# Will this change to a Trainium2 kernel pass its check?

The kernel runs 3 model parts in a row (internvit, dcn, santa) on the 8 cores of one Trainium2 chip. It is written with Tile and Bass and kept as a source tree under src/, which a build step joins into one file. The check builds it, runs it in the instruction-level simulator with the race detector on, and compares the outputs with a reference. The source before the change passes.

## The change

~~~diff
--- a/src/common/rows.py
+++ b/src/common/rows.py
@@ -75,11 +75,11 @@
             for c in range(chunks):
                 turn(env, ps[64 * d : 64 * d + 64, c, :], src[:, c, :])
         return ps[:].rearrange("p c d -> p (c d)")
-    def store(self, env, out, cuts):
+    def store(self, env, out, cuts, slots=slice(None)):
         for first, n, row in cuts:
             to = out[row : row + CORES * n, :].rearrange("(q d i) f -> d i q f", d=2, i=n)
             for i in blocks(n):
                 for d in (0, 1):
                     at = 64 * d + first
-                    env.nc.sync.dma_start(out=to[d][i], in_=env.sb[self.name][at + i.start : at + i.stop, :, :])
+                    env.nc.sync.dma_start(out=to[d][i, slots], in_=env.sb[self.name][at + i.start : at + i.stop, slots, :])
 
--- a/src/dcn/flow.py
+++ b/src/dcn/flow.py
@@ -10,19 +10,22 @@
     env.exchange.scatter(sb["dcn_hid1r"][:], sb["dcn_hid1"][:])
     first.cross(env, ring)
     env.exchange.scatter(sb["dcn_x1r"][:], sb["dcn_x1"][:])
+    back.finish_second(env)
     y0 = results.FirstHalfOfY0(env)
-    for q in range(3):
+    for q in (0, 1):
         y0.turn()
         y0.copy(q)
     return y0
-def tokens(env):
+def tokens(env, y0):
     ring, norm = env.banks.ring("dcn"), Norm(env, env.banks.ring("dcn_small"))
     env.stream.enter("dcn_deep2", depth=8, behind="third left")
     rest.deep2(env, ring)
     env.stream.enter("dcn_cross1", depth=8, upto="sa_wdown_4")
+    results.rows_of_y0s_second_half(env)
+    y0.store((0, 1))
     rest.cross1(env, ring, norm)
     deep = rest.deep3(env, ring, {0: [norm.statistics, norm.gain]})
     norm.inverse(MINE)
     norm.scale(MINE)
-    return norm, deep, back.total_second(env)
+    return norm, deep
 
--- a/src/internvit/back.py
+++ b/src/internvit/back.py
@@ -29,9 +29,7 @@
     env.exchange.gather(env.sb["dcn_xT"][:], env.sb["iv_yT0"][:], "R p c t -> S p R c t")
     mlp.down(env, 1, banks)
     send_part(env, 1)
-    warm.keep(env, banks[2], 2, env.sb["iv_hid1_0"][:])
-def total_second(env):
-    return finish.total(env, 1, env.banks.ring("y0_1"))
-def finish_second(env, ps):
-    finish.scale(env, 1, ps)
+    warm.keep(env, banks[2], 5, env.sb["iv_hid1_0"][:])
+def finish_second(env):
+    finish.scale(env, 1, finish.total(env, 1, env.banks.ring("y0_1")))
 
--- a/src/internvit/front.py
+++ b/src/internvit/front.py
@@ -88,7 +88,7 @@
     send_mix(env, 1)
     warm.keep(env, env.banks.ids("iv_warm")[0], 6, env.sb["iv_mixT"][:, 0])
     fold.bias(env, units)
-    warm.keep(env, env.banks.ids("iv_warm")[0], 9, env.sb["iv_mixT"][:, 0])
+    warm.keep(env, env.banks.ids("iv_warm")[0], 13, env.sb["iv_mixT"][:, 0])
     for step in folds:
         step()
 
--- a/src/internvit/plan.py
+++ b/src/internvit/plan.py
@@ -11,8 +11,8 @@
     "iv_mlp": (0, 1, 2, 3, 4, 5),
     "iv_small": (6, 7),
     "iv_second": (6, 7, 4),
-    "y0_0": (6, 7, 0, 1),
-    "y0_1": (0,),
+    "y0_0": (6, 4, 0, 1),
+    "y0_1": (7,),
 }
 def halves(name, shape, dtype, first, last):
     return [Buf(f"{name}{b}", shape, dtype, first[b], last[b]) for b in (0, 1)]
@@ -47,11 +47,11 @@
             Buf(f"iv_k{h}", [128, 1024], BF16, "load", "iv_proj0"),
             Buf(f"iv_max{h}", [128, 4, 65], BF16, "load", "iv_proj0"),
         ]
-    proj, up, down, finish = (("iv_proj0", "iv_proj1"), ("iv_up0", "iv_up1"), ("iv_down0", "iv_down1"), ("iv_finish0", "iv_finish1"))
+    proj, up, down, finish = (("iv_proj0", "iv_proj1"), ("iv_up0", "iv_up1"), ("iv_down0", "iv_down1"), ("iv_finish0", "dcn_first"))
     normed = ("iv_proj0", "iv_down0")
     out += halves("iv_mixr", [128, 8, 64], BF16, ("iv_values", "iv_values"), ("iv_proj0", "iv_up0"))
     out += halves("iv_xb", [128, 8, 64], F32, ("iv_attend0", "iv_attend0"), normed)
-    out += halves("iv_xbb", [128, 8, 64], F32, ("iv_attend0", "iv_attend0"), ("iv_finish0", "sa_norm"))
+    out += halves("iv_xbb", [128, 8, 64], F32, ("iv_attend0", "iv_attend0"), ("iv_finish0", "dcn_first"))
     out += halves("iv_x1", [128, 8, 64], BF16, proj, normed)
     out += halves("iv_c", [128, 8, 64], BF16, proj, normed)
     out += halves("iv_sq", [128, 8, 64], BF16, proj, normed)
@@ -62,6 +62,6 @@
         out += [Buf(f"iv_hid{b}_{m}", [128, 512], BF16, up[b], down[b]) for b in (0, 1)]
     out += halves("iv_part", [128, 8, 8, 64], BF16, down, ("iv_up1", "dcn_deep2"))
     out += halves("iv_recv", [128, 8, 512], BF16, ("iv_proj1", "iv_up1"), finish)
-    out += [Buf("iv_yT0", [128, 8, 64], BF16, "iv_finish0", "dcn_deep2"), Buf("iv_yT1", [128, 8, 64], BF16, "sa_norm", "sa_norm")]
+    out += [Buf("iv_yT0", [128, 8, 64], BF16, "iv_finish0", "dcn_deep2"), Buf("iv_yT1", [128, 8, 64], BF16, "dcn_first", "dcn_cross1")]
     return out
 
--- a/src/results.py
+++ b/src/results.py
@@ -6,7 +6,7 @@
 Y0 = (PairedRows("y0_0", 1024), PairedRows("y0_1", 1024))
 Y1, Y2 = SplitRows("y1", 1024), (Rows("y2", 0, 512), Rows("y2", 64, 512))
 def buffers():
-    out = [Y0[0].landing("dcn_first", "sa_finish"), Y0[1].landing("sa_norm", "sa_finish"), Y0[1].own("sa_norm", "sa_up")]
+    out = [Y0[0].landing("dcn_first", "sa_finish"), Y0[1].landing("dcn_deep2", "sa_finish"), Y0[1].own("dcn_deep2", "sa_norm")]
     for rows in (Y1, Y2[0]):
         out += [rows.landing("sa_norm", "sa_finish"), rows.own("sa_norm", "sa_finish")]
     return out
@@ -21,11 +21,12 @@
         self.turned.append(Y0[0].turn(self.env, self.ring, [xT[:, 2 * q + d] for d in (0, 1)]))
     def copy(self, q):
         self.env.nc.scalar.copy(self.env.sb["y0_0"][:, q, :], self.turned[q])
-    def store(self, after):
+    def store(self, slots):
         for _, rank in arms(self.env.tc, (ENG.SP,)):
             if rank == 0:
-                self.env.nc.sync.keepalive_nop([self.env.nc.sync.lower_ap(self.env.sb[n][:]) for n in after])
-                Y0[0].store(self.env, self.env.outs[0], CUTS[0])
+                if 0 in slots:
+                    Y0[1].store(self.env, self.env.outs[0], CUTS[1])
+                Y0[0].store(self.env, self.env.outs[0], CUTS[0], slice(slots[0], slots[-1] + 1))
 def clear_y2(env):
     for yT in ("sa_yT0", "sa_yT1"):
         env.nc.gpsimd.memset(env.sb[yT][:, :, PAIR:], 0.0)
@@ -36,14 +37,14 @@
 def send_y1(env, y1):
     env.nc.vector.tensor_copy(Y1.slots(env)[0], y1)
     send(env, Y1)
-def turn_second_half_of_y0(env):
+def rows_of_y0s_second_half(env):
     copy_twice(env, Y0[1], Y0[1].turn(env, env.banks.ring("y0_1"), [env.sb["iv_yT1"]]), env.nc.scalar.copy)
+    send(env, Y0[1])
 def send(env, rows):
     env.exchange.send_to_zero(rows.slots(env), rows.whole(env), rows.mine(env))
-def store_rows(env):
+def store_y1(env):
     for _, rank in arms(env.tc, (ENG.SP,)):
         if rank == 0:
-            Y0[1].store(env, env.outs[0], CUTS[1])
             Y1.store(env, env.outs[1], CUTS[0])
 def send_y2(env, half):
     rows = Y2[half]
--- a/src/santa/flow.py
+++ b/src/santa/flow.py
@@ -4,7 +4,7 @@
 from src.internvit import back
 from src.santa import finish, mlp, norm
 from src.santa.config import MINE, OTHERS
-def tokens(env, y0, dcn, deep, total):
+def tokens(env, y0, dcn, deep):
     norm.prepare(env)
     halves = [(slice(4 * g, 4 * g + 4), ps) for g, ps in enumerate(deep)]
     for chunks, ps in halves:
@@ -13,26 +13,28 @@
     env.exchange.gather(env.sb["sa_hall"][:], env.sb["sa_x"][:], "R p c t -> S p R c t")
     env.stream.enter("sa_norm", depth=8, after=["sa_hall"])
     statistics = norm.Statistics(env, env.banks.ring("sa_small"))
+    y0.turn()
     statistics.mean()
-    back.finish_second(env, total)
     y0.turn()
     statistics.variance()
     statistics.send()
-    y0.copy(3)
-    results.turn_second_half_of_y0(env)
+    spread = norm.Spread(env)
     for others in OTHERS:
         dcn.inverse(others)
+    for i, others in enumerate(OTHERS):
         dcn.scale(others)
         for chunks, ps in halves:
             dcn.join(others, chunks, ps)
+        if i == 0:
+            spread.combine()
+    y0.copy(2)
+    y0.copy(3)
+    y0.store((2, 3))
     results.clear_y2(env)
-    y0.store(["sa_hall"])
-def perceptron(env):
+    return spread
+def perceptron(env, spread):
     sb, banks = env.sb, env.banks.ids("sa_up")
-    results.send(env, results.Y0[1])
     warm.keep(env, env.banks.ids("sa_warm")[0], 10, sb["sa_wup_0"][:, 0, 0:512])
-    spread = norm.Spread(env)
-    spread.combine()
     env.tables.use(GELU)
     first = mlp.FirstUnits(env, banks[:3])
     spread.spread(env.banks.ring("sa_spread"))
@@ -40,7 +42,7 @@
     first.finish()
     results.send_y1(env, y1)
     mlp.up(env, banks[3:] + banks[:3], range(3, 8))
-    results.store_rows(env)
+    results.store_y1(env)
     for half in (0, 1):
         mlp.down(env, half, env.banks.ids("sa_down"))
         env.exchange.scatter(sb[f"sa_recv{half}"][:], sb[f"sa_part{half}"][:].rearrange("p s n t -> p s (n t)"))
--- a/src/schedule.py
+++ b/src/schedule.py
@@ -20,7 +20,7 @@
 from src.santa import plan as sa_plan
 from src.santa import weights as sa_weights
 STAGES = ["load", "iv_norm", "iv_values", "iv_attend0", "iv_proj0", "iv_proj1", "iv_up0", "iv_down0"]
-STAGES += ["iv_up1", "iv_finish0", "iv_down1", "dcn_first", "dcn_deep2", "dcn_cross1", "dcn_deep3", "iv_finish1", "dcn_join"]
+STAGES += ["iv_up1", "iv_finish0", "iv_down1", "dcn_first", "dcn_deep2", "dcn_cross1", "dcn_deep3", "dcn_join"]
 STAGES += ["sa_norm", "sa_up", "sa_down", "sa_finish"]
 def run(tc, ins, outs):
     with ExitStack() as stack:
@@ -61,8 +61,8 @@
         back.second_half(env)
         y0 = dcn_flow.columns(env)
     env.order.mark("third left", env.exchange.left)
-    with meet([sb[n][:] for n in ("dcn_hid2s", "dcn_statsr", "sa_hall", "sa_statsr")], 4, "fourth"):
-        sa_flow.tokens(env, y0, *dcn_flow.tokens(env))
-    with meet([sb[n][:] for n in (results.Y0[1].name, results.Y1.name, "sa_recv0", "sa_recv1", results.Y2[0].name)], 6, "fifth"):
-        sa_flow.perceptron(env)
+    with meet([sb[n][:] for n in ("dcn_hid2s", results.Y0[1].name, "dcn_statsr", "sa_hall", "sa_statsr")], 5, "fourth"):
+        spread = sa_flow.tokens(env, y0, *dcn_flow.tokens(env, y0))
+    with meet([sb[n][:] for n in (results.Y1.name, "sa_recv0", "sa_recv1", results.Y2[0].name)], 5, "fifth"):
+        sa_flow.perceptron(env, spread)
 
~~~

## Review

The diff removes the stage iv_finish1 from STAGES in src/schedule.py and moves the y0_1 exchange from the fifth meeting to the fourth. The question for src/schedule.py is how stages, meetings, banks and the arena are set up, and which helper files decide them.

~~~text
$ cat -n src/schedule.py | sed -n '1,70p'
1	from contextlib import ExitStack
2	from src import results
3	from src.common import consts, vectors
4	from src.common.arena import Arena
5	from src.common.banks import Banks
6	from src.common.env import Env
7	from src.common.kinds import ENG, PSUM
8	from src.common.tables import LN_EXP
9	from src.dcn import config as dcn_config
10	from src.dcn import first as dcn_first
11	from src.dcn import flow as dcn_flow
12	from src.dcn import plan as dcn_plan
13	from src.dcn import weights as dcn_weights
14	from src.internvit import back, front, qkv
15	from src.internvit import config as iv_config
16	from src.internvit import plan as iv_plan
17	from src.internvit import weights as iv_weights
18	from src.santa import config as sa_config
19	from src.santa import flow as sa_flow
20	from src.santa import plan as sa_plan
21	from src.santa import weights as sa_weights
22	STAGES = ["load", "iv_norm", "iv_values", "iv_attend0", "iv_proj0", "iv_proj1", "iv_up0", "iv_down0"]
23	STAGES += ["iv_up1", "iv_finish0", "iv_down1", "dcn_first", "dcn_deep2", "dcn_cross1", "dcn_deep3", "iv_finish1", "dcn_join"]
24	STAGES += ["sa_norm", "sa_up", "sa_down", "sa_finish"]
25	def run(tc, ins, outs):
26	    with ExitStack() as stack:
27	        pool = stack.enter_context(tc.tile_pool(name="arena", bufs=1))
28	        psum = stack.enter_context(tc.tile_pool(name="banks", bufs=1, space=PSUM))
29	        weights = iv_weights.weights(ins) + dcn_weights.weights(ins) + sa_weights.weights(ins)
30	        bufs = consts.buffers(STAGES[0], STAGES[-1]) + vectors.buffers(STAGES[0], STAGES[-1])
31	        bufs += iv_plan.buffers() + dcn_plan.buffers() + sa_plan.buffers() + results.buffers()
32	        bufs += [b for w in weights for b in w.buffers()]
33	        env = Env(tc, ins, outs, Arena(pool, STAGES, bufs), Banks(psum, iv_plan.BANKS, dcn_plan.BANKS, sa_plan.BANKS))
34	        env.stream.add(iv_weights.first_loads(ins), weights)
35	        stack.enter_context(tc.manual_schedule(engines={ENG.PE, ENG.Activation, ENG.DVE, ENG.Pool, ENG.SP}))
36	        setup(env)
37	        layers(env)
38	def setup(env):
39	    env.tables.use(LN_EXP)
40	    env.rank.on(env.nc.scalar)
41	    env.stream.enter("load", depth=8, upto="dcn_wc1_15")
42	    iv_weights.early_vectors(env)
43	    qkv.prepare(env)
44	    for page, prefix, names in (
45	        (0, "internvit", iv_config.VECTORS),
46	        (0, "dcn", dcn_config.VECTORS),
47	        (1, "dcn", dcn_config.MORE_VECTORS),
48	        (1, "santa", sa_config.VECTORS),
49	    ):
50	        for v in names:
51	            env.vectors.load(page, f"{prefix}_{v}", env.ins[f"{prefix}_{v}"][:], env.nc.gpsimd)
52	def layers(env):
53	    sb, meet = env.sb, env.exchange.open
54	    units, steps = front.keys_and_values(env)
55	    with meet([sb[n][:] for n in ("iv_mixr0", "iv_mixr1", "iv_h2all0")], 3, "first"):
56	        folds = [lambda: dcn_first.fold(env, "dcn_wd1"), lambda: dcn_first.fold(env, "dcn_wc0"), lambda: dcn_first.bias_plus_one(env)]
57	        front.attention(env, units, steps, folds)
58	    with meet([sb[n][:] for n in ("iv_h2all1", "iv_recv0")], 2, "second"):
59	        back.first_half(env)
60	    with meet([sb[n][:] for n in ("dcn_xT", "iv_recv1", "dcn_hid1r", "dcn_x1r")], 4, "third"):
61	        back.second_half(env)
62	        y0 = dcn_flow.columns(env)
63	    env.order.mark("third left", env.exchange.left)
64	    with meet([sb[n][:] for n in ("dcn_hid2s", "dcn_statsr", "sa_hall", "sa_statsr")], 4, "fourth"):
65	        sa_flow.tokens(env, y0, *dcn_flow.tokens(env))
66	    with meet([sb[n][:] for n in (results.Y0[1].name, results.Y1.name, "sa_recv0", "sa_recv1", results.Y2[0].name)], 6, "fifth"):
67	        sa_flow.perceptron(env)
~~~

Those lines showed that Arena takes STAGES and all buffers, that Banks takes three plans, and that meetings open through env.exchange.open. This grep asks which lines over src/ still name iv_finish1, which lines give bank numbers or rings, and where env.exchange.open is defined.

~~~text
$ grep -rnE 'iv_finish1|\.ring\(|\.ids\(|"(sa|dcn|y0|iv)_[a-z0-9_]+": ?\([0-9]|class (Spread|Arena|Banks|Exchange|Order|Stream)|def (open|send_to_zero)\b' src
src/internvit/front.py:22:    turns, mms = env.banks.ring("iv_turned"), env.banks.ring("iv_qkv")
src/internvit/front.py:23:    warm.keep(env, env.banks.ids("iv_warm")[0], 14, env.sb["iv_x1"][:, 0:512])
src/internvit/front.py:25:    units.plain = env.banks.ring("iv_early_scores")
src/internvit/front.py:61:        units.plain = env.banks.ring("iv_scores")
src/internvit/front.py:89:    warm.keep(env, env.banks.ids("iv_warm")[0], 6, env.sb["iv_mixT"][:, 0])
src/internvit/front.py:91:    warm.keep(env, env.banks.ids("iv_warm")[0], 9, env.sb["iv_mixT"][:, 0])
src/internvit/plan.py:4:    "iv_warm": (0,),
src/internvit/plan.py:5:    "iv_turned": (4, 5, 6, 7),
src/internvit/plan.py:6:    "iv_qkv": (2, 3),
src/internvit/plan.py:7:    "iv_early_scores": (0, 1),
src/internvit/plan.py:8:    "iv_scores": (0, 1, 2, 3),
src/internvit/plan.py:9:    "iv_shifted": (4, 5),
src/internvit/plan.py:10:    "iv_mixed": (6, 7),
src/internvit/plan.py:11:    "iv_mlp": (0, 1, 2, 3, 4, 5),
src/internvit/plan.py:12:    "iv_small": (6, 7),
src/internvit/plan.py:13:    "iv_second": (6, 7, 4),
src/internvit/plan.py:14:    "y0_0": (6, 7, 0, 1),
src/internvit/plan.py:15:    "y0_1": (0,),
src/internvit/plan.py:50:    proj, up, down, finish = (("iv_proj0", "iv_proj1"), ("iv_up0", "iv_up1"), ("iv_down0", "iv_down1"), ("iv_finish0", "iv_finish1"))
src/internvit/scores.py:16:        self.plain, self.shifted, self.mixed = (env.banks.ring(f"iv_{use}") for use in ("scores", "shifted", "mixed"))
src/internvit/back.py:8:    banks = env.banks.ids("iv_mlp")
src/internvit/back.py:9:    second, up = Project(env, 1, env.banks.ring("iv_second")), mlp.Up(env, 0, banks)
src/internvit/back.py:25:    banks = env.banks.ids("iv_mlp")
src/internvit/back.py:28:    finish.scale(env, 0, finish.total(env, 0, env.banks.ring("iv_small")))
src/internvit/back.py:34:    return finish.total(env, 1, env.banks.ring("y0_1"))
src/schedule.py:23:STAGES += ["iv_up1", "iv_finish0", "iv_down1", "dcn_first", "dcn_deep2", "dcn_cross1", "dcn_deep3", "iv_finish1", "dcn_join"]
src/dcn/flow.py:7:    ring, sb = env.banks.ring("dcn"), env.sb
src/dcn/flow.py:19:    ring, norm = env.banks.ring("dcn"), Norm(env, env.banks.ring("dcn_small"))
src/dcn/plan.py:3:BANKS = {"dcn": (0, 1, 2, 3, 4, 5), "dcn_small": (6, 7), "y1": (3,)}
src/common/arena.py:52:class Arena:
src/common/banks.py:3:class Banks:
src/common/stream.py:18:class Stream:
src/common/order.py:3:class Order:
src/common/exchange.py:4:class Exchange:
src/common/exchange.py:8:    def open(self, landing, transfers, stream):
src/common/exchange.py:37:    def send_to_zero(self, slots, whole, mine):
src/results.py:18:        self.env, self.ring, self.turned = env, env.banks.ring("y0_0"), []
src/results.py:33:    ps = Y1.turn(env, env.banks.ring("y1"), env.sb["dcn_y1"])
src/results.py:40:    copy_twice(env, Y0[1], Y0[1].turn(env, env.banks.ring("y0_1"), [env.sb["iv_yT1"]]), env.nc.scalar.copy)
src/results.py:50:    copy_twice(env, rows, rows.turn(env, env.banks.ring("y2"), env.sb[f"sa_yT{half}"]), env.nc.vector.tensor_copy)
(50 lines in all)
~~~

In the part of the list printed, iv_finish1 stands in src/internvit/plan.py line 50 and src/schedule.py line 23; classes Arena and Exchange lie in src/common. The list was cut at 40 of its 50 lines. The question for src/common/arena.py, from the buffer lifetimes in the diff, is how a tile's place is chosen and whether a neighbour's end stage includes the same stage.

~~~text
$ cat -n src/common/arena.py | sed -n '1,80p'
1	import random
2	from src.common.kinds import size_of
3	ALIGN = 64
4	SMALL = 2048
5	PROLOGUE = 3
6	LIMIT = 207 * 1024
7	class Buf:
8	    def __init__(self, name, shape, dtype, first, last, need=None, early=None):
9	        self.name, self.shape, self.dtype, self.first, self.last = name, list(shape), dtype, first, last
10	        self.need, self.early = need, early
11	    def bytes(self):
12	        n = size_of(self.dtype)
13	        for d in self.shape[1:]:
14	            n *= d
15	        return -(-n // ALIGN) * ALIGN
16	class Plan:
17	    def __init__(self, bufs, stages, seed):
18	        self.at = {s: i for i, s in enumerate(stages)}
19	        self.stages = stages
20	        self.placed, self.offset, self.born = [], {}, {}
21	        fixed, rng = [b for b in bufs if b.first is not None], random.Random(seed)
22	        rng.shuffle(fixed)
23	        weight = {b.name: b.bytes() * rng.uniform(1, 8) for b in fixed}
24	        fixed.sort(key=lambda b: (self.at[b.last] < PROLOGUE, -weight[b.name]))
25	        fits = all(self.put(b, self.at[b.first]) for b in fixed)
26	        born, self.lateness = 0, 0 if fits else float("inf")
27	        for b in bufs if fits else ():
28	            if b.first is None:
29	                tries = range(max(born, self.at[b.early]), self.at[b.need] + 1)
30	                born = next((s for s in tries if self.put(b, s)), len(stages))
31	                self.lateness += born * b.bytes() if born < len(stages) else float("inf")
32	    def put(self, b, born):
33	        last, n = self.at[b.last], b.bytes()
34	        assert born <= last, b.name
35	        busy = sorted((o, o + m) for o, m, lo, hi in self.placed if lo <= last and born <= hi)
36	        gaps, end = [], 0
37	        for o, e in busy + [(LIMIT, LIMIT)]:
38	            if o - end >= n:
39	                gaps.append((end, o))
40	            end = max(end, e)
41	        if not gaps:
42	            return False
43	        small = n < SMALL and b.first is not None
44	        spot = gaps[-1][1] - n if small else gaps[0][0] if b.first is None else min(gaps, key=lambda g: g[1] - g[0])[0]
45	        self.placed.append((spot, n, born, last))
46	        self.offset[b.name], self.born[b.name] = spot, self.stages[born]
47	        return True
48	def best_plan(bufs, stages, tries=200):
49	    plan = min((Plan(bufs, stages, seed) for seed in range(tries)), key=lambda p: p.lateness)
50	    assert plan.lateness < float("inf"), "arena: no plan fits"
51	    return plan
52	class Arena:
53	    def __init__(self, pool, stages, bufs):
54	        self.pool = pool
55	        self.bufs = {b.name: b for b in bufs}
56	        assert len(self.bufs) == len(bufs), "two buffers of one name"
57	        self.plan = best_plan(bufs, stages)
58	        self.tiles = {}
59	    def __getitem__(self, name):
60	        if name not in self.tiles:
61	            b = self.bufs[name]
62	            self.tiles[name] = self.pool.tile(b.shape, b.dtype, name=name, tag=name, offset=self.plan.offset[name])
63	        return self.tiles[name]
~~~

Exchange is defined in src/common/exchange.py line 4, with open at line 8 and send_to_zero at line 37. The question for that file, from the two meetings whose lists and counts the diff changes, is what the list and the number mean, which semaphores are counted, and who waits.

~~~text
$ cat -n src/common/exchange.py | sed -n '1,70p'
1	from contextlib import contextmanager
2	from src.common.rank import CORES, GROUP
3	from src.common.routes import Route, arms
4	class Exchange:
5	    def __init__(self, tc):
6	        self.tc, self.cc, self.left = tc, None, None
7	    @contextmanager
8	    def open(self, landing, transfers, stream):
9	        with self.tc.collective(replica_groups=GROUP, shared_outs=landing, sems=transfers + 1, stream=stream) as self.cc:
10	            self.used, self.sources, self.counted = 0, [], 0
11	            yield
12	            assert self.used == transfers, (self.used, transfers)
13	            if len(self.sources) > self.counted:
14	                self.leave()
15	    def leave(self):
16	        new, self.counted = self.sources[self.counted :], len(self.sources)
17	        inc = len(new) * self.tc.nc.gpsimd.remote_dma_broadcast_local_sem_inc
18	        self.left = self.cc.wait_inc(self.cc.sems[0], inc, acquire_for_writing=new, block_collective=True)
19	    def next_sem(self):
20	        self.used += 1
21	        return self.cc.sems[self.used]
22	    def _broadcast(self, out, mine, **form):
23	        sem = self.next_sem()
24	        inc = self.cc.remote_dma_broadcast_einops(out, mine, remote_sem=sem, local_sem=self.cc.sems[0], **form)
25	        self.sources.append(mine)
26	        self.cc.wait_inc(sem, inc, acquire=[out])
27	    def gather(self, out, mine, pattern="R p f -> S p R f"):
28	        self._broadcast(out, mine, repeat=pattern)
29	    def scatter(self, out, mine, pattern="R p S f -> S p R f"):
30	        self._broadcast(out, mine, rearrange=pattern)
31	    def swap(self, landing, mine, slots=False):
32	        sem = self.next_sem()
33	        for arm, rank in arms(self.tc):
34	            to, out = Route(arm, rank ^ 1), landing[:, rank % 2, :] if slots else landing
35	            self.cc.remote_dma(out, mine, remote_sem=sem, pid=to.pid, routing_id=to.routing_id, dma_engine_mask=to.engines)
36	            self.cc.wait_inc(sem, Route(arm, rank, rank ^ 1).engines.bit_count(), acquire=[landing])
37	    def send_to_zero(self, slots, whole, mine):
38	        sem = self.next_sem()
39	        for arm, rank in arms(self.tc):
40	            to = Route(arm, 0)
41	            if rank:
42	                self.cc.remote_dma(slots[rank], mine, remote_sem=sem, pid=to.pid, routing_id=to.routing_id, dma_engine_mask=to.engines)
43	            else:
44	                arrivals = sum(Route(arm, 0, sender).engines.bit_count() for sender in range(1, CORES))
45	                self.cc.wait_inc(sem, arrivals, acquire=[whole])
~~~

src/common/arena.py lines 33 to 46 let a tile own its bytes from its first to its last stage inclusive, and src/common/exchange.py counts transfers and waits acquire on landings; send_to_zero adds no source. The hazards are banks 0, 1, 4 and 7 held by y0 turns, the lifetimes of iv_xbb1, iv_recv1, iv_yT1 and of Spread's tiles, and SP blocking. The question for src/santa/plan.py, from Spread and sa_small in the diff, is which banks and stages it gives.

~~~text
$ cat -n src/santa/plan.py | sed -n '1,50p'
1	from src.common.arena import Buf
2	from src.common.kinds import BF16, F32
3	BANKS = {"sa_warm": (7,), "sa_up": (6, 1, 2, 4, 5, 0, 3), "sa_spread": (7,), "sa_down": (0, 1, 2, 3, 4, 5), "sa_small": (6, 7), "sa_total": (6, 7), "y2": (4, 5)}
4	def buffers():
5	    out = [Buf(f"sa_hid_{m}", [128, 192], BF16, "sa_up", "sa_down") for m in range(8)]
6	    out += [Buf(f"sa_pre_{m}", [128, 4, 48], F32, "sa_up", "sa_up") for m in range(8)]
7	    for half in (0, 1):
8	        out += [
9	            Buf(f"sa_part{half}", [128, 8, 4, 48], BF16, "sa_down", "sa_finish"),
10	            Buf(f"sa_recv{half}", [128, 8, 192], BF16, "sa_norm", "sa_finish"),
11	            Buf(f"sa_yT{half}", [128, 4, 64], BF16, "sa_norm", "sa_finish"),
12	        ]
13	    return out + [
14	        Buf("sa_x", [128, 8, 50], BF16, "dcn_deep3", "sa_finish"),
15	        Buf("sa_hall", [128, 8, 8, 50], BF16, "dcn_deep2", "sa_up"),
16	        Buf("sa_c", [128, 8, 48], BF16, "sa_norm", "sa_norm"),
17	        Buf("sa_sq", [128, 8, 48], BF16, "sa_norm", "sa_norm"),
18	        Buf("sa_stats", [1, 2, 48], F32, "sa_norm", "sa_finish"),
19	        Buf("sa_statsr", [1, 8, 2, 48], F32, "dcn_deep2", "sa_up"),
20	        Buf("sa_scratch", [1, 2, 4, 48], F32, "sa_up", "sa_up"),
21	        Buf("sa_rows", [1, 2, 4, 48], F32, "sa_up", "sa_up"),
22	        Buf("sa_rows_parts", [1, 2, 2, 4, 48], BF16, "sa_up", "sa_up"),
23	        Buf("sa_total", [128, 4, 48], F32, "sa_up", "sa_up"),
24	        Buf("sa_inv", [128, 4, 48], F32, "sa_up", "sa_up"),
25	        Buf("sa_coef", [128, 8, 2], F32, "sa_up", "sa_up"),
26	    ]
~~~

Exchange counts transfers, so fourth needs five and fifth five sends. The question from the diff's moved Spread constructor and combine is what src/santa/norm.py reads, writes and allocates there.

~~~text
$ grep -rnE '\S' src/santa/norm.py
1:from src.common import halves
2:from src.common.kinds import repeat
3:from src.dcn.norm import sides
4:from src.santa.config import EPS, HALF, MINE, OWN, PAIR
5:def tokens(env, chunks=slice(None)):
6:    return sides(env.sb["dcn_y1"][:])[:, chunks, :, MINE]
7:def prepare(env):
8:    for i, name in enumerate(("g_m", "b_m")):
9:        env.nc.vector.tensor_copy(env.sb["sa_x"][:, :, PAIR + i], env.vectors.cols(f"santa_{name}"))
10:def gain(env, chunks):
11:    g = repeat(repeat(env.vectors.cols("santa_g_m")[:, chunks], 2, 2), 3, OWN)
12:    out = env.sb["sa_x"][:, chunks, 0:PAIR].rearrange("p m (s t) -> p m s t", s=2)
13:    env.nc.vector.tensor_mul(out, tokens(env, chunks), g)
14:class Statistics:
15:    def __init__(self, env, ring):
16:        self.env, self.nc, self.sb = env, env.nc, env.sb
17:        self.means, self.squares = (ring.next([128, 2, OWN]) for _ in range(2))
18:        self.weights = env.consts.mean[HALF * 128][:]
19:    def mean(self):
20:        x, c, sq = tokens(self.env), self.sb["sa_c"][:], self.sb["sa_sq"][:]
21:        for m in range(HALF):
22:            self.nc.tensor.matmul(self.means[:], self.weights, x[:, m], start=m == 0, stop=m == HALF - 1)
23:        self.nc.vector.tensor_sub(c.rearrange("p m (s t) -> p m s t", s=2), x, repeat(self.means[:], 1, HALF))
24:        self.nc.vector.tensor_mul(sq, c, c)
25:    def variance(self):
26:        stats = self.sb["sa_stats"]
27:        for m in range(HALF):
28:            out = self.squares[:].rearrange("p s t -> p (s t)")
29:            self.nc.tensor.matmul(out, self.weights, self.sb["sa_sq"][:, m, :], start=m == 0, stop=m == HALF - 1)
30:        for i, ps in enumerate((self.means, self.squares)):
31:            self.nc.scalar.copy(stats[:, i, :], ps[0:1].rearrange("p s t -> p (s t)"))
32:    def send(self):
33:        self.env.exchange.gather(self.sb["sa_statsr"][:], self.sb["sa_stats"][:], "R p k t -> S p R k t")
34:class Spread:
35:    def __init__(self, env):
36:        self.env, self.nc, self.sb = env, env.nc, env.sb
37:        self.rows, self.parts = self.sb["sa_rows"], self.sb["sa_rows_parts"]
38:    def combine(self):
39:        mine, other = (self.sb["sa_statsr"][:, h::2].rearrange("p q k t -> p k q t") for h in (0, 1))
40:        halves.combine(self.env, self.rows[:, 0], self.rows[:, 1], self.sb["sa_scratch"][:], mine, other, EPS)
(50 lines in all)
~~~

src/santa/plan.py lines 20 to 22 begin sa_scratch, sa_rows and sa_rows_parts at sa_up, while src/santa/norm.py now takes them during sa_norm: line 37 before the first pass of dcn.scale, combine (lines 38 to 40) between two passes; the diff leaves those lines alone. The question for src/dcn/norm.py, whose sides norm.py imports, is which tiles dcn.inverse, scale and join read in the second pass.

~~~text
$ cat -n src/dcn/norm.py | sed -n '1,75p'
1	from src.common import halves
2	from src.common.kinds import ACT, ALU, repeat
3	from src.common.tokens import OWN
4	from src.dcn.config import CHUNKS, EPS
5	MINE = CHUNKS // 2
6	FIRST = MINE // 2
7	def sides(ap):
8	    dims = " ".join("abc"[: len(ap.shape) - 2])
9	    return ap.rearrange(f"p {dims} (s t) -> p {dims} s t", t=OWN)
10	class Norm:
11	    def __init__(self, env, ring):
12	        self.env, self.nc, self.sb = env, env.nc, env.sb
13	        self.means, self.squares = ring.next([128, 2, 2 * OWN]), ring.next([128, 2 * OWN])
14	        self.c, self.sq = self.sb["dcn_c"], self.sb["dcn_sq"]
15	    def product(self, ps, chunks):
16	        z = self.sb["dcn_z"][:, : chunks.stop - chunks.start]
17	        self.nc.vector.tensor_mul(z, ps[:], self.sb["dcn_pair"][:, chunks].rearrange("p m s t -> p m (s t)"))
18	        return z
19	    def first(self, ps):
20	        z = self.product(ps, slice(0, FIRST))
21	        self.nc.vector.tensor_add(self.sb["dcn_x2"][:], z, self.sb["dcn_x1own"][:, :FIRST])
22	    def pivot(self):
23	        nc, sb, pivot, out = self.nc, self.sb, self.sb["dcn_pivot"], self.means[:, 0, :]
24	        for m in range(FIRST):
25	            nc.tensor.matmul(out, self.env.consts.mean[FIRST * 128][:], sb["dcn_x2"][:, m, :], start=m == 0, stop=m == FIRST - 1)
26	        nc.scalar.copy(pivot[:], out)
27	        nc.vector.tensor_sub(sb["dcn_x1p"][:], sb["dcn_x1own"][:, FIRST:], repeat(pivot[:], 1, MINE - FIRST))
28	    def rest(self, ps, chunks):
29	        z = self.product(ps, chunks)
30	        self.nc.vector.tensor_add(self.c[:, chunks], z, self.sb["dcn_x1p"][:, chunks.start - FIRST : chunks.stop - FIRST])
31	        self.square(chunks)
32	    def center_first(self):
33	        self.nc.vector.tensor_sub(self.c[:, :FIRST], self.sb["dcn_x2"][:], repeat(self.sb["dcn_pivot"][:], 1, FIRST))
34	        self.square(slice(0, FIRST))
35	    def square(self, chunks):
36	        self.nc.scalar.activation(self.sq[:, chunks], self.c[:, chunks], ACT.Square)
37	    def statistics(self):
38	        nc, sb, weights = self.nc, self.sb, self.env.consts.mean[MINE * 128][:]
39	        mean, stats, ss = self.means[:, 1, :], sb["dcn_stats"], sb["dcn_ss"]
40	        for m in range(FIRST, MINE):
41	            if m == FIRST + 2:
42	                self._squares(range(0, m), weights)
43	            nc.tensor.matmul(mean, weights, self.c[:, m, :], start=m == FIRST, stop=m == MINE - 1)
44	        self._squares(range(FIRST + 2, MINE), weights)
45	        nc.vector.tensor_add(stats[:, 0, :], mean, sb["dcn_pivot"][:])
46	        nc.scalar.activation(ss[:], mean, ACT.Square)
47	        nc.vector.tensor_sub(stats[:, 1, :], self.squares[:], ss[:])
48	        self.env.exchange.swap(sb["dcn_statsr"][:], stats[:])
49	    def _squares(self, chunks, weights):
50	        for m in chunks:
51	            self.nc.tensor.matmul(self.squares[:], weights, self.sq[:, m, :], start=m == 0, stop=m == MINE - 1)
52	    def gain(self):
53	        g = self.env.vectors.spread("dcn_g_n", 2 * OWN)
54	        self.nc.vector.tensor_mul(self.c[:], self.c[:], g)
55	    def inverse(self, tokens):
56	        view = lambda name: sides(self.sb[name][:])
57	        mine, other, scratch = (view(n)[:, :, :, tokens] for n in ("dcn_stats", "dcn_statsr", "dcn_scratch"))
58	        total, pivot = view("dcn_total")[:, :, tokens], view("dcn_pivot")[:, :, tokens]
59	        halves.combine(self.env, view("dcn_inv")[:, :, tokens], total, scratch, mine, other, EPS)
60	        self.nc.vector.scalar_tensor_tensor(total, total, 0.5, pivot, ALU.mult, ALU.subtract)
61	    def scale(self, tokens):
62	        mean, inv = (sides(self.sb[f"dcn_{n}"][:])[:, :, tokens] for n in ("total", "inv"))
63	        c, t, u = (sides(self.sb[f"dcn_{n}"][:])[:, :, :, tokens] for n in "ctu")
64	        g = repeat(repeat(self.env.vectors.cols("dcn_g_n"), 2, 2), 3, len(range(OWN)[tokens]))
65	        self.nc.vector.tensor_mul(u, repeat(mean, 1, MINE), g)
66	        self.nc.vector.tensor_sub(t, c, u)
67	        self.nc.vector.tensor_mul(u, t, repeat(inv, 1, MINE))
68	    def join(self, tokens, chunks, deep):
69	        u, y1 = (sides(self.sb[name][:])[:, chunks, :, tokens] for name in ("dcn_u", "dcn_y1"))
70	        self.nc.vector.tensor_add(y1, u, sides(deep[:])[:, :, :, tokens])
~~~

The three sa_up tiles are used one stage early, so another tile may still own their bytes. The question for src/dcn/plan.py, reached from dcn.scale and dcn.join in the changed loop, is which dcn tiles end at sa_norm or before, and their sizes.

~~~text
$ cat -n src/dcn/plan.py | sed -n '1,45p'
1	from src.common.arena import Buf
2	from src.common.kinds import BF16, F32
3	BANKS = {"dcn": (0, 1, 2, 3, 4, 5), "dcn_small": (6, 7), "y1": (3,)}
4	def buffers():
5	    return [
6	        Buf("dcn_bc0p1", [128, 2], F32, "load", "dcn_first"),
7	        Buf("dcn_xT", [128, 8, 8, 64], BF16, "iv_up1", "sa_norm"),
8	        Buf("dcn_own", [128, 2, 8, 64], BF16, "dcn_first", "dcn_first"),
9	        Buf("dcn_hid1", [128, 8, 256], BF16, "dcn_first", "dcn_deep2"),
10	        Buf("dcn_hid1r", [128, 8, 256], BF16, "iv_up1", "dcn_deep2"),
11	        Buf("dcn_x1", [128, 8, 256], BF16, "dcn_first", "dcn_deep2"),
12	        Buf("dcn_x1r", [128, 8, 256], BF16, "iv_up1", "dcn_cross1"),
13	        Buf("dcn_pair", [128, 8, 2, 64], BF16, "dcn_first", "dcn_cross1"),
14	        Buf("dcn_x1own", [128, 8, 128], BF16, "dcn_cross1", "dcn_cross1"),
15	        Buf("dcn_z", [128, 4, 128], F32, "dcn_cross1", "dcn_cross1"),
16	        Buf("dcn_x2", [128, 4, 128], BF16, "dcn_cross1", "dcn_cross1"),
17	        Buf("dcn_pivot", [128, 128], F32, "dcn_cross1", "sa_norm"),
18	        Buf("dcn_x1p", [128, 4, 128], F32, "dcn_cross1", "dcn_cross1"),
19	        Buf("dcn_c", [128, 8, 128], BF16, "dcn_cross1", "sa_norm"),
20	        Buf("dcn_sq", [128, 8, 128], BF16, "dcn_cross1", "dcn_deep3"),
21	        Buf("dcn_ss", [128, 128], F32, "dcn_deep3", "dcn_deep3"),
22	        Buf("dcn_stats", [128, 2, 128], F32, "dcn_deep3", "sa_norm"),
23	        Buf("dcn_statsr", [128, 2, 128], F32, "dcn_deep2", "sa_norm"),
24	        Buf("dcn_hid2", [128, 512], BF16, "dcn_deep2", "sa_norm"),
25	        Buf("dcn_hid2s", [128, 2, 512], BF16, "dcn_deep2", "dcn_deep3"),
26	        Buf("dcn_scratch", [128, 2, 128], F32, "dcn_deep3", "sa_norm"),
27	        Buf("dcn_total", [128, 128], F32, "dcn_deep3", "sa_norm"),
28	        Buf("dcn_inv", [128, 128], F32, "dcn_deep3", "sa_norm"),
29	        Buf("dcn_t", [128, 8, 128], F32, "dcn_deep3", "sa_norm"),
30	        Buf("dcn_u", [128, 8, 128], F32, "dcn_deep3", "sa_norm"),
31	        Buf("dcn_y1", [128, 8, 128], BF16, "dcn_deep3", "sa_finish"),
32	    ]
~~~

src/dcn/norm.py lines 61 to 67 show that each dcn.scale pass reads dcn_total and dcn_inv and writes dcn_t and dcn_u; src/dcn/plan.py lines 27 to 30 keep all four only to sa_norm, so sa_rows may share their bytes between passes. The question for docs, from pool.tile with offset in Arena, is what a new tile over a still used one does.

~~~text
$ grep -rnE '[Oo]verlap|offset=|released? (tile|slot)|[Dd]eadlock|use.after|stale' docs
(library or docs, not printed)
~~~

The docs lines pointed to docs/trainium-docs/programming-models/02-tile.md line 29, which names a section on tile offsets, without giving its line. The question for that one page, since Arena passes an offset for each tile, is what happens to a tile when a later tile is made over its bytes, and which error follows.

~~~text
$ grep -rnE '[Oo]ffset|[Dd]eadlock|[Rr]elease' docs/trainium-docs/programming-models/02-tile.md
(library or docs, not printed)
~~~

The page answered: a tile's first write over earlier tiles' bytes waits for their last use, and, inside a manual_schedule region, an instruction waiting for a pool slot whose release hangs solely on something written after it on its own engine ends the compile in a deadlock. The question, from halves.combine in Spread, is where combine is defined and what it writes.

~~~text
$ grep -rnE 'OTHERS|def combine|def deep3|def deep2|def cross1|ring\.next|ring, |nc\.(scalar|vector)\.[a-z_]+\((out|total|scratch|inv)' src
src/internvit/proj.py:13:    ps = ring.next([128, CHUNKS, OWN], BF16)
src/internvit/proj.py:30:        env.nc.vector.scalar_tensor_tensor(out[:, m, :], ps[:, i, :], env.vectors.col(gain, m), x[:, m, :], ALU.mult, ALU.add)
src/internvit/proj.py:34:        self.columns = ColumnNorm(env, x1, ring.next([128, 2, OWN]), inv, c, sq, EPS)
src/internvit/norm_in.py:22:        nc.vector.scalar_tensor_tensor(inv[:, 1:2], mean, -1.0, inv[:, 0:1], ALU.mult, ALU.mult)
src/internvit/norm_in.py:43:        self.pairs = [ring.next([128, 2, 512], BF16) for _ in range(CHUNKS // 2)]
src/internvit/front.py:6:        self.env, self.half, self.ring, self.ps = env, half, ring, []
src/internvit/front.py:8:        self.ps.append(self.ring.next([128, 4, 64]))
src/internvit/fold.py:7:    ps = ring.next([128, 4])
src/internvit/finish.py:6:    ps = ring.next([128, CHUNKS, OWN])
src/internvit/weights.py:19:        nc.scalar.dma_start(out=raw[:, 8 * i : 8 * i + 8], in_=ins[f"internvit_{n}"][:].rearrange("(p c) -> p c", c=8))
src/internvit/weights.py:21:        nc.scalar.dma_start(out=rows[i : i + 1, :], in_=ins[f"internvit_b_{n}"][:].unsqueeze(0))
src/internvit/weights.py:27:            env.nc.scalar.dma_start(out=env.sb["iv_own"][first : first + n, b, :], in_=x[ds(me * n + row, n), :])
src/internvit/scores.py:56:            self.nc.vector.tensor_mul(out, pick(acc[mine, :], half, first, n, row), pick(inv[mine, 0, :], half, first, n, row))
src/internvit/qkv.py:18:        sb, self.ps = env.sb, ring.next([128, 512])
src/internvit/qkv.py:26:        self.env, self.half, self.ps = env, half, ring.next([128, 4, 128])
src/internvit/qkv.py:37:            self.env.nc.scalar.copy(out[:, :, 3 * h, :], self.ps[:, :, 64 * h : 64 * h + 64])
src/dcn/first.py:22:    ps = ring.next([128, 8, 64])
src/dcn/first.py:38:            nc.vector.scalar_tensor_tensor(out, by_pairs(ps[:]), bias, own, ALU.add, ALU.mult)
src/dcn/norm.py:13:        self.means, self.squares = ring.next([128, 2, 2 * OWN]), ring.next([128, 2 * OWN])
src/dcn/norm.py:60:        self.nc.vector.scalar_tensor_tensor(total, total, 0.5, pivot, ALU.mult, ALU.subtract)
src/dcn/flow.py:7:    ring, sb = env.banks.ring("dcn"), env.sb
src/dcn/flow.py:19:    ring, norm = env.banks.ring("dcn"), Norm(env, env.banks.ring("dcn_small"))
src/dcn/flow.py:23:    rest.cross1(env, ring, norm)
src/dcn/flow.py:24:    deep = rest.deep3(env, ring, {0: [norm.statistics, norm.gain]})
src/dcn/rest.py:11:def deep2(env, ring):
src/dcn/rest.py:12:    ps, hid2 = ring.next([128, 4, PAIR]), env.sb["dcn_hid2"][:]
src/dcn/rest.py:19:def cross1(env, ring, norm):
src/dcn/rest.py:24:        ps = ring.next([128, chunks.stop - chunks.start, PAIR])
src/dcn/rest.py:35:def deep3(env, ring, between):
src/dcn/rest.py:40:            deep.append(ring.next([128, 4, PAIR]))
src/common/halves.py:3:def combine(env, inv, total, scratch, mine, other, eps):
src/common/halves.py:10:    nc.vector.tensor_add(total, mine[:, 0], other[:, 0])
src/common/evac.py:4:    return nc.scalar.copy(out, ps) if engine == "act" else nc.vector.tensor_copy(out, ps)
src/common/evac.py:7:        nc.scalar.activation(out, ps, ACT.Identity, bias=bias, scale=gain)
src/common/evac.py:9:        nc.vector.tensor_scalar(out, ps, gain, bias, ALU.mult, ALU.add)
src/common/evac.py:12:        nc.scalar.activation(out, ps, ACT.Relu, bias=bias)
src/common/evac.py:14:        nc.vector.tensor_scalar(out, ps, bias, 0.0, ALU.add, ALU.max)
src/common/evac.py:17:    return env.nc.scalar.activation(out, ps, ACT.Gelu_apprx_tanh, bias=bias)
src/common/rows.py:20:    def turn(self, env, ring, src):
src/common/rows.py:22:        ps = ring.next([P, chunks, P], BF16)
(65 lines in all)
~~~

The question for src/common/halves.py, which src/santa/norm.py line 1 imports and whose combine Spread calls, is which engine first writes scratch.

~~~text
$ cat -n src/common/halves.py | sed -n '1,40p'
1	from src.common.kinds import ALU
2	from src.common.norms import rstd
3	def combine(env, inv, total, scratch, mine, other, eps):
4	    nc, a, b = env.nc, scratch[:, 0], scratch[:, 1]
5	    nc.vector.tensor_sub(a, mine[:, 0], other[:, 0])
6	    nc.vector.scalar_tensor_tensor(a, a, 0.25, a, ALU.mult, ALU.mult)
7	    nc.vector.tensor_add(b, mine[:, 1], other[:, 1])
8	    nc.vector.scalar_tensor_tensor(b, b, 0.5, a, ALU.mult, ALU.add)
9	    rstd(env, inv, b, eps, a)
10	    nc.vector.tensor_add(total, mine[:, 0], other[:, 0])
~~~

The exact offsets chosen by Arena were not seen, so the overlap is weighed as likely. The question now is whether the build finds a cycle of waits.

## Verdict

1. The change runs Spread.combine inside the OTHERS loop, after the first dcn.scale and join. It writes sa_rows and sa_scratch there, during sa_norm.
2. Before, combine ran in perceptron, after the last dcn.scale. src/santa/plan.py lines 20 to 22 still begin these tiles at sa_up, and the diff leaves that file alone.
3. src/dcn/plan.py lines 27 to 30 keep dcn_total, dcn_inv, dcn_t and dcn_u to sa_norm. src/common/arena.py line 35 counts only intersecting stages as busy, so the new bytes may lie on these tiles. Small tiles go to the top of the last gap (line 44), which makes sharing with dcn_total or dcn_inv likely; the chosen offsets were not printed.
4. src/dcn/norm.py lines 62 to 67 read dcn_total and dcn_inv in the later pass. Tile makes a first write wait for the last use of earlier tiles on its bytes. src/common/halves.py line 5 writes scratch on DVE, and the later scale stands behind it on DVE: a cycle.
5. Transfers: the fourth and fifth meetings each move one send, matching five and five in the diff; send_to_zero takes one semaphore (src/common/exchange.py lines 20 and 38).
6. Banks: bank 7 is shared by norm.squares and y0_1, but norm.squares is first written in statistics, after the turn. The banks of deep3, the wait of SP and the reuse of the sent y0_1 rows stay open, with less weight.
7. The overlap weighs most: likely a deadlock at build.

Forecast: deadlock.

## The check

~~~text
tile_stack_internvit_dcn_santa.py: 51 modules, 1701 lines
E   concourse.bass_interp.DeadlockException: Deadlock detected!
E   Tile sa_scratch_5478 (needed by I-5479, InstTensorTensor from src/common/halves.py:5) is waiting for a slot of tag 'sa_scratch' (without tag= or offset=, a tile's tag is its name) of pool 'arena' (bufs=1); live tiles on the bytes of that tag's free slots: dcn_total_5354.
E   Tile bank1_145_5912 (needed by I-5930, InstMatmult from src/common/matmul.py:3) is waiting for a slot of tag 'bank1' of pool 'banks' (bufs=1); all of that tag's slots are held by bank1_142_5425.
E   If the tiles on a line above must be live at the same time, raise bufs= for their tag or give some of them another tag.
E   If tiles on the same bytes must be live at the same time, give one of them other bytes, for example with offset= or a larger ring window.
Core 0 deadlocked waiting for tile slot sa_scratch_5478 (space=SB, bytes=196608, tag=Some("sa_scratch_arena_95")) in I-5479
Core 0 deadlocked waiting for tile slot bank1_145_5912 (space=PSUM, bytes=262144, tag=Some("bank1_banks_98")) in I-5930
(cores stuck: [0]; every core's waits and its program are in check.log)
1 failed
~~~

## Finding the cause

The build answered with a cycle: sa_scratch of src/common/halves.py line 5 waits for bytes that dcn_total still holds, and a bank1 tile waits for another. The question for the rest of src/santa/norm.py is where sa_rows, sa_rows_parts and sa_scratch are written.

~~~text
$ cat -n src/santa/norm.py | sed -n '34,75p'
34	class Spread:
35	    def __init__(self, env):
36	        self.env, self.nc, self.sb = env, env.nc, env.sb
37	        self.rows, self.parts = self.sb["sa_rows"], self.sb["sa_rows_parts"]
38	    def combine(self):
39	        mine, other = (self.sb["sa_statsr"][:, h::2].rearrange("p q k t -> p k q t") for h in (0, 1))
40	        halves.combine(self.env, self.rows[:, 0], self.rows[:, 1], self.sb["sa_scratch"][:], mine, other, EPS)
41	        high, low = self.parts[:, 0], self.parts[:, 1]
42	        self.nc.vector.tensor_copy(high, self.rows[:])
43	        self.nc.vector.tensor_sub(low, self.rows[:], high)
44	    def spread(self, ring):
45	        ps = ring.next([128, 2, 4, PAIR])
46	        for i in (0, 1):
47	            rhs = self.parts[:, i].rearrange("p k q t -> p (k q t)")
48	            self.nc.tensor.matmul(ps[:].rearrange("p k q t -> p (k q t)"), self.env.consts.ones[:], rhs, start=i == 0, stop=i == 1)
49	        self.nc.vector.tensor_copy(self.sb["sa_inv"][:], ps[:, 0])
50	        self.nc.vector.tensor_copy(self.sb["sa_total"][:], ps[:, 1])
~~~

The same message also names bank1_142_5425 as holder of bank 1 and bank1_145_5912 as the tile that waits. The question for check.log is which instructions stand behind the waiting instruction I-5479.

~~~text
$ grep -rnE 'bank1_142_5425|dcn_total_5354|I-5479\b|sa_rows' check.log
2:Core 0, ins I-5480, InstTensorScalarPtr from src/common/halves.py:6 deadlocked waiting for instruction I-5479, InstTensorTensor from src/common/halves.py:5 to complete in instruction I-5480
3396:Core 0, ins I-8820, BassTilePoolBoundary (release boundary of pool arena) from src/schedule.py:26 deadlocked waiting for instruction I-5479, InstTensorTensor from src/common/halves.py:5 to complete in instruction I-8820
6275:Core 0, ins I-9395, BassTileRelease from test_sim_stack_internvit_dcn_santa.py::865 deadlocked waiting for instruction I-5479, InstTensorTensor from src/common/halves.py:5 to complete in instruction I-9395
10346:Core 0 deadlocked waiting for tile slot sa_scratch_5478 (space=SB, bytes=196608, tag=Some("sa_scratch_arena_95")) in instruction I-5479
21808:E   Tile sa_scratch_5478 (needed by I-5479, InstTensorTensor from src/common/halves.py:5) is waiting for a slot of tag 'sa_scratch' (without tag= or offset=, a tile's tag is its name) of pool 'arena' (bufs=1); live tiles on the bytes of that tag's free slots: dcn_total_5354.
21809:E   Tile bank1_145_5912 (needed by I-5930, InstMatmult from src/common/matmul.py:3) is waiting for a slot of tag 'bank1' of pool 'banks' (bufs=1); all of that tag's slots are held by bank1_142_5425.
~~~

The earlier view of halves.py left open on which engine rstd runs, which decides whether the copies that free bank 1 stand behind combine. The question for src/common/norms.py, imported in halves.py line 2, is which engine rstd uses.

~~~text
$ cat -n src/common/norms.py | sed -n '1,40p'
1	from src.common.kinds import ACT, ALU, repeat
2	from src.common.tables import LN_EXP
3	def row_stats(nc, stats, x, parts, mv=None, width=512):
4	    for j in parts:
5	        nc.vector.bn_stats(stats[:, j, :], x[:, j * width : (j + 1) * width])
6	    if mv is not None:
7	        nc.vector.bn_aggr(mv, stats.rearrange("p a b -> p (a b)"))
8	def rstd(env, out, var, eps, scratch):
9	    nc = env.nc
10	    env.tables.use(LN_EXP)
11	    nc.scalar.activation(scratch, var, ACT.Ln, bias=env.consts.eps_for(eps)[: var.shape[0]])
12	    nc.scalar.activation(out, scratch, ACT.Exp, scale=-0.5)
13	def center_scale(nc, out, x, mean, inv):
14	    nc.vector.tensor_scalar(out, x, mean, inv, ALU.subtract, ALU.mult)
15	class ColumnNorm:
16	    def __init__(self, env, x, ps, inv, center, square, eps, group=8):
17	        self.env, self.nc, self.x, self.ps, self.inv, self.eps = env, env.nc, x, ps, inv, eps
18	        self.center, self.square = center, square
19	        self.chunks = x.shape[1]
20	        self.groups = [slice(g, g + group) for g in range(0, self.chunks, group)]
21	        self.weights = env.consts.mean[self.chunks * 128][:]
22	    def _mean(self, i, x, chunks):
23	        for c in range(chunks.start, chunks.stop):
24	            last = self.nc.tensor.matmul(self.ps[:, i, :], self.weights, x[:, c, :], start=c == 0, stop=c == self.chunks - 1)
25	        return last
26	    def mean(self):
27	        return [self._mean(0, self.x, g) for g in self.groups][-1]
28	    def squares(self, engine="act"):
29	        for g in self.groups:
30	            mean, c, sq = repeat(self.ps[:, 0, :], 1, g.stop - g.start), self.center[:, g, :], self.square[:, g, :]
31	            self.nc.vector.tensor_sub(c, self.x[:, g, :], mean)
32	            if engine == "act":
33	                self.nc.scalar.activation(sq, c, ACT.Square)
34	            else:
35	                self.nc.vector.tensor_mul(sq, c, c)
36	    def variance(self):
37	        for g in self.groups:
38	            self._mean(1, self.square, g)
39	        rstd(self.env, self.inv[:, 0, :], self.ps[:, 1, :], self.eps, self.inv[:, 1, :])
40	    def gain(self, gain):
~~~

rstd runs two activations on the Scalar engine, and src/santa/norm.py lines 40 to 43 write sa_scratch, sa_rows and sa_rows_parts during combine. The question for check.log is whether it shows the readers of dcn_total and bank1_142_5425.

~~~text
$ grep -rnE '(sym_ap\((dcn_total|bank1_142|bank0_1[0-9]+|sa_rows|sa_rows_parts|y0_0)_[0-9]+)' check.log
13405:I-1418:  PE Matmult no_sync_deps=[I-1415] out=[sym_ap(bank0_106_1405)] in=[sym_ap(iv_hid0_0_1378), sym_ap(iv_wdown_0_146)] start_tensor_calc=True stop_tensor_calc=False tile_size=(128, 128) tile_position=(0, 0)  layer=timed_kernel
13406:I-1419:  PE Matmult no_sync_deps=[I-1418] out=[sym_ap(bank0_106_1405)] in=[sym_ap(iv_hid0_1_1381), sym_ap(iv_wdown_1_147)] start_tensor_calc=False stop_tensor_calc=False tile_size=(128, 128) tile_position=(0, 0)  layer=timed_kernel
13407:I-1420:  PE Matmult no_sync_deps=[I-1419] out=[sym_ap(bank0_106_1405)] in=[sym_ap(iv_hid0_2_1391), sym_ap(iv_wdown_2_148)] start_tensor_calc=False stop_tensor_calc=False tile_size=(128, 128) tile_position=(0, 0)  layer=timed_kernel
13408:I-1421:  PE Matmult no_sync_deps=[I-1420] out=[sym_ap(bank0_106_1405)] in=[sym_ap(iv_hid0_3_1401), sym_ap(iv_wdown_3_149)] start_tensor_calc=False stop_tensor_calc=True tile_size=(128, 128) tile_position=(0, 0)  update:S[groups_made]++1 layer=timed_kernel
13410:I-1423: ACT TensorCopy no_sync_deps=[I-1422] out=[sym_ap(iv_part0_1403)] in=[sym_ap(bank0_106_1405)]  update:S[groups_emptied_act]++1 layer=timed_kernel
13443:I-1456:  PE Matmult no_sync_deps=[I-1455] out=[sym_ap(bank0_106_1405)] in=[sym_ap(iv_hid0_0_1378), sym_ap(iv_wdown_0_146)] start_tensor_calc=True stop_tensor_calc=False tile_size=(128, 128) tile_position=(0, 0)  layer=timed_kernel
13444:I-1457:  PE Matmult no_sync_deps=[I-1456] out=[sym_ap(bank0_106_1405)] in=[sym_ap(iv_hid0_1_1381), sym_ap(iv_wdown_1_147)] start_tensor_calc=False stop_tensor_calc=False tile_size=(128, 128) tile_position=(0, 0)  layer=timed_kernel
13445:I-1458:  PE Matmult no_sync_deps=[I-1457] out=[sym_ap(bank0_106_1405)] in=[sym_ap(iv_hid0_2_1391), sym_ap(iv_wdown_2_148)] start_tensor_calc=False stop_tensor_calc=False tile_size=(128, 128) tile_position=(0, 0)  layer=timed_kernel
13446:I-1459:  PE Matmult no_sync_deps=[I-1458] out=[sym_ap(bank0_106_1405)] in=[sym_ap(iv_hid0_3_1401), sym_ap(iv_wdown_3_149)] start_tensor_calc=False stop_tensor_calc=True tile_size=(128, 128) tile_position=(0, 0)  update:S[groups_made]++1 layer=timed_kernel
13448:I-1461: ACT TensorCopy no_sync_deps=[I-1460] out=[sym_ap(iv_part0_1403)] in=[sym_ap(bank0_106_1405)]  update:S[groups_emptied_act]++1 layer=timed_kernel
13496:I-1566:  PE Matmult out=[sym_ap(bank0_116_1558)] in=[sym_ap(iv_hid1_0_1481), sym_ap(iv_wdown_0_146)] start_tensor_calc=True stop_tensor_calc=False tile_size=(128, 128) tile_position=(0, 0)  layer=timed_kernel
13497:I-1567:  PE Matmult no_sync_deps=[I-1566] out=[sym_ap(bank0_116_1558)] in=[sym_ap(iv_hid1_1_1482), sym_ap(iv_wdown_1_147)] start_tensor_calc=False stop_tensor_calc=False tile_size=(128, 128) tile_position=(0, 0)  layer=timed_kernel
13498:I-1568:  PE Matmult no_sync_deps=[I-1567] out=[sym_ap(bank0_116_1558)] in=[sym_ap(iv_hid1_2_1483), sym_ap(iv_wdown_2_148)] start_tensor_calc=False stop_tensor_calc=False tile_size=(128, 128) tile_position=(0, 0)  layer=timed_kernel
[cut]
~~~

The copies of the y0 turns likely follow combine's activations on the Scalar engine. Since the change also moved iv_finish1's work into dcn_first, the question for src/internvit/finish.py is which tiles total and scale touch.

~~~text
$ cat -n src/internvit/finish.py | sed -n '1,40p'
1	from src.common.matmul import accumulate
2	from src.common.tokens import OWN
3	from src.internvit.config import CHUNKS
4	from src.internvit.proj import add_scaled
5	def total(env, half, ring):
6	    ps = ring.next([128, CHUNKS, OWN])
7	    pairs = [(env.consts.identity[:], env.sb[f"iv_recv{half}"][:, r, :]) for r in range(8)]
8	    accumulate(env.nc, ps[:].rearrange("p c t -> p (c t)"), pairs)
9	    return ps
10	def scale(env, half, ps):
11	    add_scaled(env, "internvit_ls_m", ps, env.sb[f"iv_xbb{half}"], env.sb[f"iv_yT{half}"], range(CHUNKS))
~~~

The question for src/santa/flow.py, named in the diff, is the exact order in which the changed loop calls dcn.scale, dcn.join and spread.combine and when the y0 copies come.

~~~text
$ cat -n src/santa/flow.py | sed -n '1,50p'
1	from src import results
2	from src.common import warm
3	from src.common.tables import GELU
4	from src.internvit import back
5	from src.santa import finish, mlp, norm
6	from src.santa.config import MINE, OTHERS
7	def tokens(env, y0, dcn, deep):
8	    norm.prepare(env)
9	    halves = [(slice(4 * g, 4 * g + 4), ps) for g, ps in enumerate(deep)]
10	    for chunks, ps in halves:
11	        dcn.join(MINE, chunks, ps)
12	        norm.gain(env, chunks)
13	    env.exchange.gather(env.sb["sa_hall"][:], env.sb["sa_x"][:], "R p c t -> S p R c t")
14	    env.stream.enter("sa_norm", depth=8, after=["sa_hall"])
15	    statistics = norm.Statistics(env, env.banks.ring("sa_small"))
16	    y0.turn()
17	    statistics.mean()
18	    y0.turn()
19	    statistics.variance()
20	    statistics.send()
21	    spread = norm.Spread(env)
22	    for others in OTHERS:
23	        dcn.inverse(others)
24	    for i, others in enumerate(OTHERS):
25	        dcn.scale(others)
26	        for chunks, ps in halves:
27	            dcn.join(others, chunks, ps)
28	        if i == 0:
29	            spread.combine()
30	    y0.copy(2)
31	    y0.copy(3)
32	    y0.store((2, 3))
33	    results.clear_y2(env)
34	    return spread
35	def perceptron(env, spread):
36	    sb, banks = env.sb, env.banks.ids("sa_up")
37	    warm.keep(env, env.banks.ids("sa_warm")[0], 10, sb["sa_wup_0"][:, 0, 0:512])
38	    env.tables.use(GELU)
39	    first = mlp.FirstUnits(env, banks[:3])
40	    spread.spread(env.banks.ring("sa_spread"))
41	    y1 = results.turn_y1(env)
42	    first.finish()
43	    results.send_y1(env, y1)
44	    mlp.up(env, banks[3:] + banks[:3], range(3, 8))
45	    results.store_y1(env)
46	    for half in (0, 1):
47	        mlp.down(env, half, env.banks.ids("sa_down"))
48	        env.exchange.scatter(sb[f"sa_recv{half}"][:], sb[f"sa_part{half}"][:].rearrange("p s n t -> p s (n t)"))
49	    warm.keep(env, env.banks.ids("sa_warm")[0], 8, sb["sa_wdown_0"][:, 0, 0:512])
50	    ring = env.banks.ring("sa_total")
~~~

finish.py showed total reading iv_recv and scale using iv_xbb and iv_yT; flow.py lines 24 to 31 put combine between two passes and the y0 copies after; check.log's cut list did not show the readers of dcn_total or bank1_142_5425. The question now is whether earlier birth stages for Spread's three tiles cure the cycle.

The message names sa_scratch, first written at src/common/halves.py line 5, waiting for bytes that the live dcn_total holds. The change moved spread.combine into the loop of src/santa/flow.py (lines 24 to 29), within sa_norm, but src/santa/plan.py lines 20 to 22 still begin sa_scratch, sa_rows and sa_rows_parts at sa_up. Since dcn_total ends at sa_norm, the arena saw no shared stage and gave both the same bytes. On DVE, the combine after the first pass waits for the last read of dcn_total, and that read, in the next pass's scale (src/dcn/norm.py line 65), stands behind combine on DVE. The bank1 line likely follows from this: the y0 copies come after combine's activations on the Scalar engine.

~~~diff
--- a/src/santa/plan.py
+++ b/src/santa/plan.py
@@ -17,9 +17,9 @@
         Buf("sa_sq", [128, 8, 48], BF16, "sa_norm", "sa_norm"),
         Buf("sa_stats", [1, 2, 48], F32, "sa_norm", "sa_finish"),
         Buf("sa_statsr", [1, 8, 2, 48], F32, "dcn_deep2", "sa_up"),
-        Buf("sa_scratch", [1, 2, 4, 48], F32, "sa_up", "sa_up"),
-        Buf("sa_rows", [1, 2, 4, 48], F32, "sa_up", "sa_up"),
-        Buf("sa_rows_parts", [1, 2, 2, 4, 48], BF16, "sa_up", "sa_up"),
+        Buf("sa_scratch", [1, 2, 4, 48], F32, "sa_norm", "sa_up"),
+        Buf("sa_rows", [1, 2, 4, 48], F32, "sa_norm", "sa_up"),
+        Buf("sa_rows_parts", [1, 2, 2, 4, 48], BF16, "sa_norm", "sa_up"),
         Buf("sa_total", [128, 4, 48], F32, "sa_up", "sa_up"),
         Buf("sa_inv", [128, 4, 48], F32, "sa_up", "sa_up"),
         Buf("sa_coef", [128, 8, 2], F32, "sa_up", "sa_up"),
~~~

The arena likely finds a plan with the three tiles apart from every tile live in sa_norm, the build should no longer report a cycle, and the check should pass. The less certain points are the SP wait for the y0_1 rows on rank 0 and the space left in the arena.

~~~text
tile_stack_internvit_dcn_santa.py: 51 modules, 1701 lines
Relative error of output 0 in the simulator: 3.244e-03
Relative error of output 1 in the simulator: 5.148e-03
Relative error of output 2 in the simulator: 5.715e-03
1 passed
~~~

## Why

The change put spread.combine into the loop of src/santa/flow.py, after the first dcn.scale pass, while src/santa/plan.py still began sa_scratch at sa_up. dcn_total ended at sa_norm, so src/common/arena.py could place both on the same bytes, and the build's deadlock message names sa_scratch waiting for the live dcn_total. The later scale, which reads dcn_total, stood behind combine on DVE: a cycle. Beginning sa_scratch, sa_rows and sa_rows_parts at sa_norm made the check pass. That run changed three births together, so it does not isolate whether the latter two mattered, nor how the bank1 wait hung on sa_scratch. Here, combine between the scale passes failed with its tiles born at sa_up and held with them born at sa_norm; births at sa_up held where combine followed the last pass.

Read before the verdict: src/schedule.py:1-70, src/common/arena.py:1-80, src/common/exchange.py:1-70, src/santa/plan.py:1-50, src/dcn/norm.py:1-75, src/dcn/plan.py:1-45, src/common/halves.py:1-40.
